# Will this change to a Trainium2 kernel pass its check?

The kernel runs 3 model parts in a row (tinyllama, hgrn, minicpm2) on the 8 cores of one Trainium2 chip. It is written with Tile and Bass and kept as a source tree under src/, which a build step joins into one file. The check builds it, runs it in the instruction-level simulator with the race detector on, and compares the outputs with a reference. The source before the change passes.

## The change

~~~diff
--- a/src/common/stream.py
+++ b/src/common/stream.py
@@ -1,7 +1,7 @@
 from src.common.order import Mark
 class Load:
-    def __init__(self, name, shape, pieces, calm=False):
-        self.name, self.shape, self.pieces, self.calm = name, shape, pieces, calm
+    def __init__(self, name, shape, pieces, calm=False, aside=()):
+        self.name, self.shape, self.pieces, self.calm, self.aside, self.aside_mark = name, shape, pieces, calm, aside, None
         self.after, self.freed, self.mark, self.tile = [], None, None, None
     def bytes(self):
         n = 2
@@ -58,6 +58,14 @@
             else:
                 self.sent += 1
                 x.mark = self._send(x, x.pieces, self.sems[self.sent % self.SEMS])
+    def send_aside(self, engine, *names):
+        sem, count = self.cx.tc.alloc_semaphore("aside"), 0
+        for x in (self.loads[n] for n in names):
+            assert not x.after and x.aside_mark is None, x.name
+            for part, source in x.aside:
+                engine.dma_start(out=part(x.tile), in_=source).then_inc(sem, 16)
+                count += 16
+            x.aside_mark = Mark(sem, count)
     def _send(self, x, pieces, sem):
         sp, count = self.cx.nc.sync, self.counts.get(sem.name, 0)
         if count:
@@ -73,8 +81,8 @@
     def get(self, name):
         self.advance()
         x = self.loads[name]
-        assert x.mark is not None, f"{name} has not been sent for"
-        return x.tile, x.mark
+        assert x.mark is not None and (x.aside_mark or not x.aside), f"{name} has not been sent for"
+        return x.tile, [x.mark, x.aside_mark] if x.aside else x.mark
     def free(self, name, *marks):
         self.loads[name].freed = marks
         self.advance()
--- a/src/schedule.py
+++ b/src/schedule.py
@@ -41,6 +41,7 @@
     run(entries[0])
     t_weights.rotary(cx, t.p, slice(1, 3))
     cx.consts.load_own()
+    cx.stream.send_aside(cx.nc.scalar, "w_gate", "w_up")
     cx.exchange.open()
     t.own.load()
     t_weights.own_columns(cx, t.p)
@@ -73,10 +74,12 @@
     keep_warm(cx, 2, "wo")
     step(attends[1])
     t.own.turn()
-    step(x1s[0], attends[2])
-    run(x1s[0], attends[1], outputs[1])
+    run(x1s[0])
+    step(attends[2])
+    run(attends[1], outputs[1])
     step(attends[2], attends[2])
     run(attends[2], outputs[2])
+    keep_warm(cx, 10, "w_gate")
     t_in.join_columns(cx, t)
     weave(ins[0], x1s[1], pause(3), x1s[2])
     t.vectors.load(t.vectors.cleared)
@@ -101,9 +104,9 @@
     gates, h.x1s = ([f(cx, h, i) for i in three] for f in (h_gates.gates, h_output.finish))
     part = cx.exchange.ends("part")
     weave(gates[0], pause(4), t.ends[2])
+    t_out.send_rows(cx, t)
     h.msg_free, h.flow_free = cx.exchange.ends("y0"), [t.y0[2]]
     weave(gates[1], pause(4), h_output.output(cx, h, 0, 0, *part))
-    t_out.send_rows(cx, t)
     weave(gates[2], pause(2), h.x1s[0])
     run(h_output.output(cx, h, 1, 1, *part))
 def recurrence_feed_forward(cx, h):
--- a/src/tinyllama/ffn_in.py
+++ b/src/tinyllama/ffn_in.py
@@ -12,9 +12,9 @@
     if b == 2 * WHOLE:
         half, _ = cx.stream.get("gu_half")
         return (lambda k: half[:, k, :]), s.half
-    w, here = cx.stream.get(("w_gate", "w_up")[b % 2])
-    c = 128 * (b // 2)
-    return (lambda k: w[:, k, c : c + 128]), here
+    up, c = (b // 4, b % 4) if b < 8 else (b - 8, 4)
+    w, here = cx.stream.get(("w_gate", "w_up")[up])
+    return (lambda k: w[:, k, 128 * c : 128 * c + 128]), here
 def ffn_in(cx, s, i):
     nc, p = cx.nc, s.p
     x, arrived = p.x1all[i], s.x1all[i]
@@ -25,7 +25,7 @@
     marks = {}
     for b in range(2 * WHOLE + 1):
         block, here = _block(cx, s, b)
-        (bank, free), at = ((g, u)[b % 2], b // 2) if b < 8 else (rest, b - 8)
+        (bank, free), at = ((g, u)[b // 4], b % 4) if b < 8 else (rest, b - 8)
         waits = [*free, here, arrived]
         marks[b] = cx.pe.tick(chain(cx, bank.f[:, T * at : T * at + T], [(block(k), x_tiles[k]) for k in range(16)], {0: waits}))
         if b == 4:
--- a/src/tinyllama/weights.py
+++ b/src/tinyllama/weights.py
@@ -8,7 +8,7 @@
     x = [Load(f"x{i}", [128, D], [(lambda t: t[:], ins["x"][T * i : T * i + T, :])]) for i in range(TILES)]
     view = lambda n: ins[n].rearrange("(p j) n -> p (j n)", j=STEP)
     qkv = [Load(n, [128, 16, w], [(lambda t: t[:].rearrange("p j n -> p (j n)"), view(n))]) for n, w in (("w_q", QUERY), ("w_k", KEYS), ("w_v", KEYS))]
-    gu = [Load(n, [128, 16, FF], _rows_of_x1(ins[n])) for n in ("w_gate", "w_up")]
+    gu = [Load(n, [128, 16, FF], *(lambda low, high: (low, False, high))(*_rows_of_x1(ins[n]))) for n in ("w_gate", "w_up")]
     down = ins["w_down"][0 : 128 * WHOLE, :].rearrange("(k p) n -> p k n", p=128)
     wd = [Load(f"wd{j}", [128, 2, D], cut([(lambda t: t[:], down[:, 2 * j : 2 * j + 2, :])], 1), calm=True) for j in range(2)]
     wd.append(Load("wd2", [128, 2, D], [(lambda t: t[:, 0, :], down[:, 4, :]), (lambda t: t[0:HALF, 1, :], ins["w_down"][128 * WHOLE : FF, :])], calm=True))
@@ -23,10 +23,11 @@
         *wd,
     ]
 def _rows_of_x1(w):
-    out = [(lambda t: t[:].rearrange("p (c h) n -> p c h n", h=2)[:, :, 0], w[0:NEXT_D, :].rearrange("(c r) n -> r c n", r=NEXT)[0:128])]
+    out = [], []
     for c in range(8):
+        out[0].append((lambda t, c=c: t[:, 2 * c], w[NEXT * c : NEXT * c + 128, :]))
         for h, row in enumerate((NEXT * c + 128, NEXT_D + REST * c)):
-            out.append((lambda t, c=c, h=h: t[64 * h : 64 * h + 64, 2 * c + 1], w[row : row + REST, :]))
+            out[h].append((lambda t, c=c, h=h: t[64 * h : 64 * h + 64, 2 * c + 1], w[row : row + REST, :]))
     return out
 def gain_pieces(ins):
     return [(0, slice(0, D), ins["g_a"][:])]
~~~

## Review

The diff splits the w_gate and w_up loads over two queues and reorders ffn_in blocks. How does src/common/stream.py place tiles, send loads and count semaphores?

~~~text
$ cat -n src/common/stream.py | sed -n '1,80p'
1	from src.common.order import Mark
2	class Load:
3	    def __init__(self, name, shape, pieces, calm=False):
4	        self.name, self.shape, self.pieces, self.calm = name, shape, pieces, calm
5	        self.after, self.freed, self.mark, self.tile = [], None, None, None
6	    def bytes(self):
7	        n = 2
8	        for x in self.shape[1:]:
9	            n *= x
10	        return -(-n // 32) * 32
11	class Pad:
12	    def __init__(self, size):
13	        self.size = size
14	class Gate:
15	    def __init__(self, mark):
16	        self.mark = mark
17	class Stream:
18	    SEMS = 14
19	    def __init__(self, cx, loads):
20	        self.cx, self.queue = cx, [x for x in loads if not isinstance(x, Pad)]
21	        self.loads = {x.name: x for x in loads if isinstance(x, Load)}
22	        self.sems = [cx.tc.alloc_semaphore(f"stream{k}") for k in range(self.SEMS)]
23	        self.calm_sems = [cx.tc.alloc_semaphore(f"calm{k}") for k in range(2)]
24	        self.counts, self.sent = {}, 0
25	        size = cx.arena.end["ring"] - cx.arena.start["ring"]
26	        head, live = 0, []
27	        for x in loads:
28	            if isinstance(x, Pad):
29	                head += x.size
30	            if not isinstance(x, Load):
31	                continue
32	            if head + x.bytes() > size:
33	                head = 0
34	            lo, hi = head, head + x.bytes()
35	            x.after = [y for a, b, y in live if a < hi and lo < b]
36	            left = [(a, min(b, lo), y) for a, b, y in live if a < lo] + [(max(a, hi), b, y) for a, b, y in live if b > hi]
37	            live = left + [(lo, hi, x)]
38	            x.tile = cx.arena.tile("ring", x.name, x.shape, at=lo)
39	            head = hi
40	    def advance(self):
41	        cx, nc = self.cx, self.cx.nc
42	        while self.queue and self._may_go(self.queue[0]):
43	            x = self.queue.pop(0)
44	            if isinstance(x, Gate):
45	                cx.hold(nc.sync, x.mark())
46	                continue
47	            if callable(x):
48	                x()
49	                continue
50	            if not x.pieces:
51	                x.mark = [m for y in x.after for m in y.freed]
52	                continue
53	            for y in x.after:
54	                cx.hold(nc.sync, *y.freed)
55	            if x.calm:
56	                for n, piece in enumerate(x.pieces):
57	                    x.mark = [x.mark[-1] if n else None, self._send(x, [piece], self.calm_sems[n % 2])]
58	            else:
59	                self.sent += 1
60	                x.mark = self._send(x, x.pieces, self.sems[self.sent % self.SEMS])
61	    def _send(self, x, pieces, sem):
62	        sp, count = self.cx.nc.sync, self.counts.get(sem.name, 0)
63	        if count:
64	            self.cx.hold(sp, Mark(sem, count))
65	        for part, source in pieces:
66	            source = source(sp) if callable(source) else source
67	            sp.dma_start(out=part(x.tile), in_=source).then_inc(sem, 16)
68	            count += 16
69	        self.counts[sem.name] = count
70	        return Mark(sem, count)
71	    def _may_go(self, x):
72	        return x.mark() is not None if isinstance(x, Gate) else callable(x) or all(y.freed is not None for y in x.after)
73	    def get(self, name):
74	        self.advance()
75	        x = self.loads[name]
76	        assert x.mark is not None, f"{name} has not been sent for"
77	        return x.tile, x.mark
78	    def free(self, name, *marks):
79	        self.loads[name].freed = marks
80	        self.advance()
~~~

Loads go from nc.sync in queue order, and lines 53-54 hold only the sync queue for freed predecessors; send_aside relies on an empty x.after (assert). Where do w_gate and w_up lie in the ring, and which source rows do their pieces read?

~~~text
$ cat -n src/tinyllama/weights.py | sed -n '1,75p'
1	from concourse import bass
2	from src.common.order import Mark
3	from src.common.rows import cut, plain
4	from src.common.stream import Load, Pad
5	from src.common.types import ALU
6	from src.tinyllama.config import D, FF, HALF, KEYS, NEXT, NEXT_D, OWN, QUERY, REST, STEP, T, TILES, WHOLE
7	def loads(cx, ins):
8	    x = [Load(f"x{i}", [128, D], [(lambda t: t[:], ins["x"][T * i : T * i + T, :])]) for i in range(TILES)]
9	    view = lambda n: ins[n].rearrange("(p j) n -> p (j n)", j=STEP)
10	    qkv = [Load(n, [128, 16, w], [(lambda t: t[:].rearrange("p j n -> p (j n)"), view(n))]) for n, w in (("w_q", QUERY), ("w_k", KEYS), ("w_v", KEYS))]
11	    gu = [Load(n, [128, 16, FF], _rows_of_x1(ins[n])) for n in ("w_gate", "w_up")]
12	    down = ins["w_down"][0 : 128 * WHOLE, :].rearrange("(k p) n -> p k n", p=128)
13	    wd = [Load(f"wd{j}", [128, 2, D], cut([(lambda t: t[:], down[:, 2 * j : 2 * j + 2, :])], 1), calm=True) for j in range(2)]
14	    wd.append(Load("wd2", [128, 2, D], [(lambda t: t[:, 0, :], down[:, 4, :]), (lambda t: t[0:HALF, 1, :], ins["w_down"][128 * WHOLE : FF, :])], calm=True))
15	    return [
16	        x[0],
17	        *qkv,
18	        *x[1:],
19	        Load("wo", [128, 2, D], plain(ins["w_o"])),
20	        Pad(5632),
21	        *gu,
22	        Load("gu_half", [128, 16, 2 * HALF], []),
23	        *wd,
24	    ]
25	def _rows_of_x1(w):
26	    out = [(lambda t: t[:].rearrange("p (c h) n -> p c h n", h=2)[:, :, 0], w[0:NEXT_D, :].rearrange("(c r) n -> r c n", r=NEXT)[0:128])]
27	    for c in range(8):
28	        for h, row in enumerate((NEXT * c + 128, NEXT_D + REST * c)):
29	            out.append((lambda t, c=c, h=h: t[64 * h : 64 * h + 64, 2 * c + 1], w[row : row + REST, :]))
30	    return out
31	def gain_pieces(ins):
32	    return [(0, slice(0, D), ins["g_a"][:])]
33	def own_pieces(cx, ins):
34	    g = ins["g_m"]
35	    return [
36	        (0, slice(0, 128), lambda e: g[bass.ds(cx.pid(e) * NEXT, 128)]),
37	        (1, slice(0, 64), lambda e: g[bass.ds(cx.pid(e) * NEXT + 128, 64)]),
38	        (1, slice(64, 128), lambda e: g[bass.ds(cx.pid(e) * REST + NEXT_D, 64)]),
39	    ]
40	def own_columns(cx, p):
41	    pool, sem = cx.nc.gpsimd, cx.tc.alloc_semaphore("xown_in")
42	    x, pid = cx.inputs("tinyllama")["x"].rearrange("(i p) n -> p i n", p=T), cx.pid(cx.nc.gpsimd)
43	    pool.dma_start(out=p.xown[:, :, 0:NEXT], in_=x[:, :, bass.ds(pid * NEXT, NEXT)]).then_inc(sem, 16)
44	    pool.dma_start(out=p.xown[:, :, NEXT:OWN], in_=x[:, :, bass.ds(pid * REST + NEXT_D, REST)]).then_inc(sem, 16)
45	    p.xown_in = Mark(sem, 32)
46	def rotary(cx, p, tiles):
47	    ins, sem = cx.inputs("tinyllama"), cx.tc.alloc_semaphore(f"rotary{tiles.start}_in")
48	    for j, n in enumerate(("cos", "sin")):
49	        src = ins[n].rearrange("(i p) e -> p i e", p=128)[:, tiles]
50	        cx.nc.scalar.dma_start(out=p.cs[:, tiles, j, :], in_=src).then_inc(sem, 16)
51	    p.cs_in[tiles.start] = Mark(sem, 32)
52	def shape_rotary(cx, p, tiles):
53	    dve = cx.nc.vector
54	    cx.hold(dve, p.cs_in[tiles.start])
55	    for h in range(2):
56	        half = slice(32 * h, 32 * h + 32)
57	        cx.dve.tick(dve.tensor_copy(p.cos[:, tiles, half], p.cs[:, tiles, 0, :]))
58	        end = cx.dve.tick(dve.tensor_scalar(p.sin[:, tiles, half], p.cs[:, tiles, 1, :], (-1.0, 1.0)[h], None, ALU.mult))
59	    p.ready.update({i: end for i in range(tiles.start, tiles.stop)})
~~~

What is the order of phases in src/schedule.py, and what runs between the aside send and the first use of w_gate?

~~~text
$ cat -n src/schedule.py | sed -n '1,80p'
1	from src.common.context import Context
2	from src.common.order import at_gap, pause, run, step, weave
3	from src.common.pipes import warm
4	from src.hgrn import ffn_in as h_in, ffn_out as h_out, gates as h_gates, output as h_output, weights as h_weights
5	from src.minicpm2 import cache as m_cache, entry as m_entry, ffn as m_ffn, output as m_output, project as m_project
6	from src.minicpm2 import scores as m_scores, values as m_values, warm as m_warm, weights as m_weights
7	from src.states import states
8	from src.tinyllama import attend as t_attend, entry as t_entry, ffn_in as t_in, ffn_out as t_out, output as t_output
9	from src.tinyllama import project as t_project, weights as t_weights
10	def build(tc, ins, outs):
11	    cx = Context(tc, ins, outs)
12	    with cx.stack:
13	        t, h, m = states(cx)
14	        with cx.critical("prompt"):
15	            prompt(cx, t, h, m)
16	        with cx.critical("recurrence"):
17	            recurrence(cx, t, h)
18	            recurrence_feed_forward(cx, h)
19	            arrived(cx, t.p.mixed, t.rows)
20	        store(cx, outs[0], t.p.mixed)
21	        tc.no_sync_barrier()
22	        with cx.critical("decode_attention"):
23	            decode_attention(cx, h, m)
24	        with cx.critical("decode_hidden"):
25	            decode_hidden(cx, h, m)
26	        store(cx, outs[1], h.p.parts)
27	        tc.no_sync_barrier()
28	        with cx.critical("decode_last"):
29	            m_ffn.ffn_out(cx, m)
30	            cx.exchange.finish()
31	            arrived(cx, [m.p.y2all], [m.y2all])
32	        cx.nc.sync.dma_start(out=outs[2][:, :], in_=flat(m.p.y2all))
33	def prompt(cx, t, h, m):
34	    three = range(3)
35	    projects, attends, outputs, x1s, ins, outs, t.ends = ([f(cx, t, i) for i in three] for f in (t_project.project, t_attend.attend, t_output.output, t_output.finish, t_in.ffn_in, t_out.ffn_out, t_out.finish))
36	    entries = [t_entry.entry(cx, t, i) for i in three]
37	    cx.stream.advance()
38	    t.vectors.clear()
39	    cx.consts.identity(t.gains.load, lambda: t_weights.rotary(cx, t.p, slice(0, 1)), cx.consts.load_mask)
40	    t.gains.turn()
41	    run(entries[0])
42	    t_weights.rotary(cx, t.p, slice(1, 3))
43	    cx.consts.load_own()
44	    cx.exchange.open()
45	    t.own.load()
46	    t_weights.own_columns(cx, t.p)
47	    x, here = cx.stream.get("x0")
48	    warm(cx, 8, x[:, 0:512], here)
49	    cx.stream.free("x0", *t.x_read[0], cx.pe.now())
50	    t_weights.shape_rotary(cx, t.p, slice(0, 1))
51	    step(projects[0], projects[0])
52	    cx.consts.shape_mask()
53	    keep_warm(cx, 9)
54	    run(projects[0])
55	    keep_warm(cx, 3)
56	    step(attends[0], entries[1], entries[1], attends[0])
57	    t_weights.shape_rotary(cx, t.p, slice(1, 3))
58	    keep_warm(cx, 2)
59	    step(projects[1], attends[0])
60	    run(entries[1])
61	    cx.stream.free("x1", *t.x_read[1])
62	    step(projects[1])
63	    run(attends[0])
64	    step(entries[2])
65	    keep_warm(cx, 3)
66	    run(outputs[0], projects[1])
67	    step(entries[2], projects[2], attends[1])
68	    run(entries[2])
69	    cx.stream.free("x2", *t.x_read[2])
70	    step(projects[2], attends[1])
71	    keep_warm(cx, 7, "wo")
72	    run(projects[2])
73	    keep_warm(cx, 2, "wo")
74	    step(attends[1])
75	    t.own.turn()
76	    step(x1s[0], attends[2])
77	    run(x1s[0], attends[1], outputs[1])
78	    step(attends[2], attends[2])
79	    run(attends[2], outputs[2])
80	    t_in.join_columns(cx, t)
~~~

weights.py lines 19-24 put w_gate and w_up after a Pad; send_aside puts both loads on one "aside" semaphore, marking a running count after each load. What do keep_warm and the rest of the schedule do with these marks?

~~~text
$ cat -n src/schedule.py | sed -n '80,159p'
80	    t_in.join_columns(cx, t)
81	    weave(ins[0], x1s[1], pause(3), x1s[2])
82	    t.vectors.load(t.vectors.cleared)
83	    h_weights.bias(cx, h.p)
84	    m_weights.rotary(cx, m.p)
85	    run(ins[1])
86	    t.vectors.turn()
87	    h_weights.forget_bias(cx, h)
88	    m_weights.shape_rotary(cx, m.p)
89	    run(ins[2])
90	    run(outs[0])
91	    run(outs[1])
92	    weave(outs[2], pause(1), t.ends[0])
93	    run(t.ends[1])
94	def keep_warm(cx, count, name="w_q"):
95	    w, here = cx.stream.get(name)
96	    warm(cx, count, w[:].rearrange("p k n -> p (k n)")[:, 0:512], here)
97	def recurrence(cx, t, h):
98	    three = range(3)
99	    h.glu_done, h.trail_free = t.glu_done, [t.down[2]]
100	    h_gates.join_columns(cx, h)
101	    gates, h.x1s = ([f(cx, h, i) for i in three] for f in (h_gates.gates, h_output.finish))
102	    part = cx.exchange.ends("part")
103	    weave(gates[0], pause(4), t.ends[2])
104	    h.msg_free, h.flow_free = cx.exchange.ends("y0"), [t.y0[2]]
105	    weave(gates[1], pause(4), h_output.output(cx, h, 0, 0, *part))
106	    t_out.send_rows(cx, t)
107	    weave(gates[2], pause(2), h.x1s[0])
108	    run(h_output.output(cx, h, 1, 1, *part))
109	def recurrence_feed_forward(cx, h):
110	    ins = [h_in.ffn_in(cx, h, i) for i in range(3)]
111	    out = lambda i, slot, *before: h_out.ffn_out(cx, h, i, slot, *cx.exchange.ends(*before))
112	    weave(ins[0], h_output.output(cx, h, 2, 0, *cx.exchange.ends("s0")), pause(4), h.x1s[1])
113	    run(out(0, 1, "s1"))
114	    weave(ins[1], pause(5), h.x1s[2])
115	    run(out(1, 0, "s2"))
116	    h_out.finish(cx, h, 0)
117	    run(ins[2])
118	    weave(out(2, 1, "half0"), pause(2), at_gap(h_out.finish, cx, h, 1))
119	    cx.stream.free("h_wd", cx.pe.now())
120	def decode_attention(cx, h, m):
121	    keys = m_cache.turn_keys(cx, m)
122	    for _ in range(5):
123	        step(keys)
124	    h_out.finish(cx, h, 2)
125	    m.y1, m.early_free, m.hidden_free = h.y1[2], [h.x1[2]], cx.pe.now()
126	    m_entry.entry(cx, m)
127	    m_project.clear_queries(cx, m)
128	    run(keys)
129	    m_warm.warm_up(cx, m, 16)
130	    h_out.send_rows(cx, h, (0, 1))
131	    m_project.project(cx, m)
132	    m_warm.warm_up(cx, m, 4)
133	    m_scores.scores(cx, m)
134	    m_warm.warm_up(cx, m, 10)
135	    m_values.values(cx, m)
136	    m_warm.warm_up(cx, m, 16)
137	    m_output.output(cx, m)
138	    m_warm.warm_up(cx, m, 14)
139	def decode_hidden(cx, h, m):
140	    h_out.send_rows(cx, h, (2,), m.mixall, m.x1all)
141	    m_ffn.ffn_in(cx, m)
142	    m_warm.warm_up(cx, m, 12)
143	    arrived(cx, h.p.parts, [*h.rows, m.hall])
144	def arrived(cx, tiles, marks):
145	    sp = cx.nc.sync
146	    cx.hold(sp, *marks)
147	    sp.clobber_nop([sp.lower_ap(t[:]) for t in tiles])
148	def flat(tile):
149	    return tile[:].rearrange("p c n -> p (c n)")
150	def store(cx, out, tiles):
151	    for i, t in enumerate(tiles):
152	        cx.nc.sync.dma_start(out=out[128 * i : 128 * i + 128, :], in_=flat(t))
~~~

The hazards to weigh: the shared "aside" count for w_gate, ring overlap of the two loads, and marks held as a list. Where do docs/ pages speak of the order in which transfers on one queue complete?

~~~text
$ grep -rnE '(same queue|one queue|in order|FIFO|out of order|any order)' docs
(library or docs, not printed)
~~~

How do the marks and hold in src/common/order.py work, and do they accept nested lists?

~~~text
$ cat -n src/common/order.py | sed -n '1,80p'
1	from collections import namedtuple
2	Mark = namedtuple("Mark", "sem value section", defaults=(None,))
3	class Progress:
4	    def __init__(self, cx, name):
5	        self.cx, self.sem, self.count = cx, cx.tc.alloc_semaphore(name), 0
6	    def tick(self, inst):
7	        inst.then_inc(self.sem, 1)
8	        self.count += 1
9	        return self.now()
10	    def now(self):
11	        return Mark(self.sem, self.count, self.cx.section) if self.count else None
12	class Holds:
13	    def __init__(self, cx):
14	        self.cx, self.passed = cx, {}
15	    def __call__(self, engine, *marks):
16	        for m in marks:
17	            if isinstance(m, list):
18	                self(engine, *m)
19	                continue
20	            if m is None or m.section not in (None, self.cx.section):
21	                continue
22	            key = engine.engine, m.sem.name, m.section
23	            if self.passed.get(key, 0) < m.value:
24	                engine.wait_ge(m.sem, m.value)
25	                self.passed[key] = m.value
26	def run(*stages):
27	    for s in stages:
28	        for _ in s:
29	            pass
30	def step(*stages):
31	    for s in stages:
32	        next(s, None)
33	def pause(gaps):
34	    for _ in range(gaps):
35	        yield
36	def at_gap(stage, *args):
37	    stage(*args)
38	    yield
39	def weave(main, *others):
40	    left = list(others)
41	    for _ in main:
42	        while left:
43	            if next(left[0], left) is left:
44	                left.pop(0)
45	                continue
46	            break
47	    run(*left)
~~~

How does src/tinyllama/ffn_in.py use PSUM banks g, u and rest and the marks dictionary after the block order changes?

~~~text
$ cat -n src/tinyllama/ffn_in.py | sed -n '1,80p'
1	from src.common.glu import glu_columns
2	from src.common.norm import gathered_root, row
3	from src.common.pipes import chain
4	from src.tinyllama.config import D, FF, HALF, T, WHOLE
5	def join_columns(cx, s):
6	    half, room = cx.stream.get("gu_half")
7	    for j, n in enumerate(("w_gate", "w_up")):
8	        w, here = cx.stream.get(n)
9	        cx.hold_pool(here, *room)
10	        s.half = cx.pool.tick(cx.nc.gpsimd.tensor_copy(half[:, :, HALF * j : HALF * j + HALF], w[:, :, 128 * WHOLE : FF]))
11	def _block(cx, s, b):
12	    if b == 2 * WHOLE:
13	        half, _ = cx.stream.get("gu_half")
14	        return (lambda k: half[:, k, :]), s.half
15	    w, here = cx.stream.get(("w_gate", "w_up")[b % 2])
16	    c = 128 * (b // 2)
17	    return (lambda k: w[:, k, c : c + 128]), here
18	def ffn_in(cx, s, i):
19	    nc, p = cx.nc, s.p
20	    x, arrived = p.x1all[i], s.x1all[i]
21	    cols = p.cols[:, 9 + 3 * (i % 2) : 12 + 3 * (i % 2)]
22	    r = gathered_root(cx, cols, x[:], 8, D, 128, arrived)
23	    x_tiles = [x[:, k // 2, T * (k % 2) : T * (k % 2) + T] for k in range(16)]
24	    g, u, rest = (cx.arena.wide.take() for _ in range(3))
25	    marks = {}
26	    for b in range(2 * WHOLE + 1):
27	        block, here = _block(cx, s, b)
28	        (bank, free), at = ((g, u)[b % 2], b // 2) if b < 8 else (rest, b - 8)
29	        waits = [*free, here, arrived]
30	        marks[b] = cx.pe.tick(chain(cx, bank.f[:, T * at : T * at + T], [(block(k), x_tiles[k]) for k in range(16)], {0: waits}))
31	        if b == 4:
32	            line = row(cx, p.row[i][:], cols[:, 2:3], r)
33	        if b == 7:
34	            blocks = lambda v: v.rearrange("p (b t) -> p b t", t=T)
35	            read, s.glu_done = glu_columns(cx, p.glu, blocks(p.hid[i][:, 0:512]), blocks(g[0].f), blocks(u[0].f), p.row[i][:], 4, 128, marks[7], line, s.glu_done)
36	            cx.arena.wide.give(g[0], read)
37	            cx.arena.wide.give(u[0], read)
38	        if b < 2 * WHOLE:
39	            yield
40	    if i == 2:
41	        for load in ("w_gate", "w_up", "gu_half"):
42	            cx.stream.free(load, marks[2 * WHOLE])
43	    f, hid, one = rest[0].f, p.hid[i], lambda v: v.unsqueeze(1)
44	    glu_columns(cx, p.glu, one(hid[:, 512:640]), one(f[:, 0:128]), one(f[:, 128:256]), p.row[i][:], 1, 128, marks[10], line, s.glu_done)
45	    read, s.glu_done = glu_columns(cx, p.glu, one(hid[0:64, 640:768]), one(f[0:64, 256:384]), one(f[64:128, 256:384]), p.row[i][:], 1, 64, cx.dve.now())
46	    cx.arena.wide.give(rest[0], read)
47	    s.hid[i] = s.glu_done
~~~

order.py line 17 accepts nested lists. The grep in docs pointed to 05-dma-engines.md lines 131, 425 and 427. What do lines 415-440 say of transfers that share a queue and a semaphore?

~~~text
$ cat -n docs/trainium-docs/engines/05-dma-engines.md | sed -n '410,440p'
(library or docs, not printed)
~~~

05-dma-engines.md lines 423-427 say that, on one queue of one SDMA engine, an earlier descriptor may still be writing when a later one completes, that DMAs are not ordered across the 16 engines, and that a transfer's data has landed once its full increment has arrived. Where do src/ files place the ring in the arena?

~~~text
$ grep -rnE '"ring"|def to_first|def gather\(|def ends|def warm|def chain|class Arena|"aside"' src
src/minicpm2/warm.py:3:def warm_up(cx, s, count):
src/common/arena.py:4:    "ring": 121600,
src/common/arena.py:28:class Arena:
src/common/stream.py:25:        size = cx.arena.end["ring"] - cx.arena.start["ring"]
src/common/stream.py:38:            x.tile = cx.arena.tile("ring", x.name, x.shape, at=lo)
src/common/pipes.py:2:def warm(cx, count, rhs, *after):
src/common/pipes.py:8:def chain(cx, out, pairs, waits=None):
src/common/exchange.py:11:    def gather(self, name, every, mine, *after):
src/common/exchange.py:23:    def to_first(self, name, tiles, *after):
src/common/exchange.py:42:    def ends(self, *kinds):
~~~

The ring is 121600 bytes by arena.py line 4. Which lines of docs/ say how several transfers on one semaphore must be waited for?

~~~text
$ grep -rnE '(one|same|shared?) sem|then_inc\(sem, 16\)|cumulative|wait_ge.*(16|32)|full increment' docs
(library or docs, not printed)
~~~

The grep pointed to 05-dma-engines.md line 152 on two transfers sharing a semaphore. What do lines 145-160 say of that case?

~~~text
$ cat -n docs/trainium-docs/engines/05-dma-engines.md | sed -n '125,160p'
(library or docs, not printed)
~~~

05-dma-engines.md line 152 says that a wait below the total on a semaphore shared by transfers in flight can pass early, and it advises a semaphore for each slot in flight. What values do D, FF, NEXT, REST, HALF and WHOLE have, so that the ring offsets can be worked out?

~~~text
$ grep -rnE = src/tinyllama/config.py
1:TOKENS, TILES, T = 384, 3, 128
2:D, OWN, NEXT, REST = 2048, 256, 192, 64
3:NEXT_D = 8 * NEXT
4:HEADS, E = 4, 64
5:QUERY, KEYS = HEADS * E, E
6:QKV = QUERY + 2 * KEYS
7:FF, WHOLE, HALF = 704, 5, 64
8:STEP = 16
9:SCORE_SCALE = 0.125
~~~

config.py line 7 gives FF 704. The ring's end by weights.py lines 15-24 stays below 121600. Does the check report the shared aside count?

## Verdict

1. The change moves eight upper-half pieces (partitions 64 to 127) each of w_gate and w_up from nc.sync to the scalar queue, regroups ffn_in blocks, moves send_rows and x1s[0], and adds keep_warm on w_gate.
2. Before, Stream._send (stream.py lines 61-70) put all pieces of w_gate on one stream semaphore and all of w_up on another, held sync on a semaphore's old count before reuse, and readers waited for the whole load.
3. Now send_aside puts both loads on one semaphore. Eight pieces times 16 make w_gate's mark 128, and w_up follows with no wait, to 256. The tensor engine waits for 128 in the new keep_warm, and Pool does in join_columns (ffn_in.py line 9). Increments of w_up can fill 128 while a w_gate piece is still in flight, since DMA engines finish independently. This weighs most.
4. Nested marks are accepted (order.py lines 17-19). Block 10 and the g, u and rest columns agree with the regrouped order; marks[7] follows both banks on the tensor engine.
5. The ring: loads through wd2 end at 112128 bytes, within 121600, so w_gate and w_up overlap no earlier load.

Forecast: semaphore race.

## The check

~~~text
tile_stack_tinyllama_hgrn_minicpm2.py: 46 modules, 1622 lines
E   concourse.bass_interp.WorkerRaceCondition: Worker process crashed during simulation: 1 (exit code 1), 2 (exit code 1), 3 (exit code 1), 4 (exit code 1), 6 (exit code 1), 7 (exit code 1), 8 (exit code 1)
E   Worker 1 raised bass_rust.SemaphoreRace: PE (I-1034) waits for semaphore $127 aside >= 128, which can be met by Activation (I-344) (incremented it to 16), Activation (I-345) (incremented it to 32), Activation (I-346) (incremented it to 48), Activation (I-347) (incremented it to 64), Activation (I-348) (incremented it to 80), Activation (I-349) (incremented it to 96), Activation (I-350) (incremented it to 112), Activation (I-351) (incremented it to 128) and also by Activation (I-352) (incremented it to 144), Activation (I-353) (incremented it to 160), Activation (I-354) (incremented it to 176), Activation (I-355) (incremented it to 192), Activation (I-356) (incremented it to 208), Activation (I-357) (incremented it to 224), Activation (I-358) (incremented it to 240), Activation (I-359) (incremented it to 256): on hardware the wait may pass after either.
E   (The other workers' errors are in this exception's `raised`, and on stderr.)
1 failed
~~~

## Finding the cause

The check reported the semaphore race on aside at the tensor engine's wait for 128, which matches the w_gate mark, with eight increments of each load listed. Does one semaphore for each load clear the report?

The message names PE instruction I-1034, which waits for aside >= 128, and two sets of Activation transfers that can meet it: I-344 to I-351 (16 to 128) and I-352 to I-359 (144 to 256). send_aside in src/common/stream.py, added by the change, takes one semaphore for both names and keeps the count running. The eight upper-half pieces of w_gate end at 8 * 16 = 128, and w_up adds 128 more with no wait between them. The mark 128 therefore does not prove that w_gate has landed, because w_up increments can fill the count while a w_gate piece is in flight. The wait at I-1034 is likely that of keep_warm(cx, 10, "w_gate"), also added by the change. The line that sets it off is the alloc_semaphore("aside") ahead of the loop.

~~~diff
--- a/src/common/stream.py
+++ b/src/common/stream.py
@@ -59,8 +59,8 @@
                 self.sent += 1
                 x.mark = self._send(x, x.pieces, self.sems[self.sent % self.SEMS])
     def send_aside(self, engine, *names):
-        sem, count = self.cx.tc.alloc_semaphore("aside"), 0
         for x in (self.loads[n] for n in names):
+            sem, count = self.cx.tc.alloc_semaphore(f"aside_{x.name}"), 0
             assert not x.after and x.aside_mark is None, x.name
             for part, source in x.aside:
                 engine.dma_start(out=part(x.tile), in_=source).then_inc(sem, 16)
~~~

Each load then has a total of 128 on its own semaphore, and the wait for 128 needs all eight transfers of that load. The semaphore race should go away. The check likely passes, provided that one more semaphore is free and the moved steps hide no second fault.

~~~text
tile_stack_tinyllama_hgrn_minicpm2.py: 46 modules, 1622 lines
Relative error of output 0 in the simulator: 4.345e-03
Relative error of output 1 in the simulator: 6.047e-03
Relative error of output 2 in the simulator: 5.979e-03
1 passed
~~~

The fix was run again with one part left out at a time (lines of the changed kernel):
- src/common/stream.py:62: not needed, the check passes without it.
- src/common/stream.py:64: needed, the last part left.

What is left of the fix, which passes:

~~~diff
--- a/src/common/stream.py
+++ b/src/common/stream.py
@@ -61,6 +61,7 @@
     def send_aside(self, engine, *names):
         sem, count = self.cx.tc.alloc_semaphore("aside"), 0
         for x in (self.loads[n] for n in names):
+            sem, count = self.cx.tc.alloc_semaphore(f"aside_{x.name}"), 0
             assert not x.after and x.aside_mark is None, x.name
             for part, source in x.aside:
                 engine.dma_start(out=part(x.tile), in_=source).then_inc(sem, 16)
~~~

## Why

In src/common/stream.py, the changed send_aside put the scalar-queue pieces of w_gate and w_up on one semaphore, aside. The eight w_gate pieces accounted for a count of 128, and the eight w_up pieces followed with no hold in between, for a total of 256. The check raised SemaphoreRace at PE instruction I-1034, whose wait for aside >= 128 both sets of increments could meet. With a semaphore allocated for each load inside the loop, and the rest of the change kept, the check passed.

To carry away: the wait that failed named part of a count that later, unheld transfers also raised; send_aside passed with a semaphore for each load and a wait for its total, and Stream._send, before and after, holds sync on the earlier count before reusing a semaphore.

Read before the verdict: src/common/stream.py:1-80, src/tinyllama/weights.py:1-75, src/schedule.py:1-80, src/schedule.py:80-159, src/common/order.py:1-80, src/tinyllama/ffn_in.py:1-80, docs/trainium-docs/engines/05-dma-engines.md:410-440, docs/trainium-docs/engines/05-dma-engines.md:125-160.
